# Will this change to a Trainium2 kernel pass its check?

The kernel runs 3 model parts in a row (pe, gru, lumina) on the 8 cores of one Trainium2 chip. It is written with Tile and Bass and kept as a source tree under src/, which a build step joins into one file. The check builds it, runs it in the instruction-level simulator with the race detector on, and compares the outputs with a reference. The source before the change passes.

## The change

~~~diff
--- a/src/lumina/mod.py
+++ b/src/lumina/mod.py
@@ -4,19 +4,20 @@
 from src.lumina import config as c
 AF = mybir.ActivationFunctionType
 ALU = mybir.AluOpType
-def product(nc, a, t, k, s, stream, tk):
-    pe = nc.tensor
-    stream.need(pe, tk["cond"])
-    s.ct.up(pe.transpose(a.bank_bf(2, 12), t["lvrow"][:, :], k.ident[0:12, 0:12]))
-    s.cs.wait(pe, 1)
-    for ch in range(c.K):
-        stream.need(pe, tk["w_mod"][ch // 4])
+def turn_cond(nc, a, t, k, s, stream, tk):
+    stream.need(nc.tensor, tk["cond"])
+    s.ct.up(nc.tensor.transpose(a.bank_bf(6, 12), t["lvrow"][:, :], k.ident[0:12, 0:12]))
+def product(nc, a, t, s, stream, tk, chunks):
+    s.cs.wait(nc.tensor, 1)
+    for ch in chunks:
+        stream.need(nc.tensor, tk["w_mod"][ch // 4])
         for n in range(3):
-            last = pe.matmul(a.bank(7, c.W, rows=slice(32 * n, 32 * n + 1)), lhsT=t["condb"][:, ch : ch + 1], rhs=t["w_mod"][:, ch, c.W * n : c.W * n + c.W], start=ch == 0, stop=ch == c.K - 1)
-    s.md.up(last)
+            last = nc.tensor.matmul(a.bank(7, c.W, rows=slice(32 * n, 32 * n + 1)), lhsT=t["condb"][:, ch : ch + 1], rhs=t["w_mod"][:, ch, c.W * n : c.W * n + c.W], start=ch == 0, stop=ch == c.K - 1)
+    if ch == c.K - 1:
+        s.md.up(last)
 def silu(nc, a, t, s):
     s.ct.wait(nc.scalar, 1)
-    s.cs.up(nc.scalar.activation(t["condb"][:, :], a.bank_bf(2, 12), AF.Silu))
+    s.cs.up(nc.scalar.activation(t["condb"][:, :], a.bank_bf(6, 12), AF.Silu))
 def add_bias(nc, a, t, s, stream, tk):
     s.md.wait(nc.vector, 1)
     for n in range(3):
--- a/src/pe/attention.py
+++ b/src/pe/attention.py
@@ -17,7 +17,6 @@
     if n == 0:
         s.ro.wait(nc.tensor, 12)
         s.nq.wait(nc.tensor, 3)
-        s.fr.wait(nc.tensor, 6)
         s.ht.wait(nc.tensor, 10)
     if n == 1:
         s.t1.wait(nc.tensor, 6)
--- a/src/pe/back.py
+++ b/src/pe/back.py
@@ -4,22 +4,23 @@
 from src.pe import ln_m, load, proj
 def section(tc, a, t, k, ins, stream, tk):
     nc = tc.nc
-    s = Sems(tc, "pb", own="h2 mv fin", pe="vt ct md pj fm tr", act="vec cs", dve="xa st ag fi fo hr", pool="gm bb pp px ve rs xm")
+    s = Sems(tc, "pb", own="h2 mv fin", pe="vt ct md pj fm tr", act="vec cs", dve="xa st ag fi fo hr", pool="gm bb ve rs xm")
     done = {}
     a.used.clear()
     with tc.tile_critical(name="pe_back", done=done):
         ln_m.vectors(nc, a, t, k, s, stream, tk)
-        mod.product(nc, a, t, k, s, stream, tk)
         proj.project(nc, a, t, s, "g")
         proj.project(nc, a, t, s, "e")
+        mod.turn_cond(nc, a, t, k, s, stream, tk)
+        mod.product(nc, a, t, s, stream, tk, range(6))
         ln_m.transpose(nc, a, t, k, s, "g")
         ln_m.fold_mix(nc, a, t, k, s)
+        mod.product(nc, a, t, s, stream, tk, range(6, 12))
         ln_m.transpose(nc, a, t, k, s, "e")
         ln_m.store_vectors(nc, a, t, s)
         mod.silu(nc, a, t, s)
         for own in "ge":
             ln_m.store(nc, a, t, s, nc.scalar, own)
-        mod.add_bias(nc, a, t, s, stream, tk)
         for n in range(2):
             proj.add(nc, a, t, s, "g", n)
             ln_m.stats(nc, t, s, "g", n)
@@ -32,7 +33,7 @@
         ln_m.store(nc, a, t, s, nc.vector, "g")
         ln_m.normalize(nc, t, s, "e")
         ln_m.store(nc, a, t, s, nc.vector, "e")
-        proj.prepare(nc, t, s, stream, tk)
+        mod.add_bias(nc, a, t, s, stream, tk)
         ln_m.prepare(nc, t, s)
         for own in "ge":
             ln_m.rstd(nc, t, k, s, own)
--- a/src/pe/front.py
+++ b/src/pe/front.py
@@ -16,7 +16,7 @@
 def section(tc, a, t, k, ins, stream):
     nc = tc.nc
     s = Sems(tc, "pf", own="ws fin", pe="bm tr ct pj rt nr pv st2 po fl", act="be ht cd cs qb nq vv ex",
-             dve="vec st ag hr t1 qc ro sq nk kb cl fm rc nd", pool="ve rs fr wo")
+             dve="vec st ag hr t1 qc ro sq nk kb cl fm rc nd", pool="ve rs wo pp px")
     done = {}
     a.used.clear()
     with tc.tile_critical(name="pe_front", done=done):
@@ -25,7 +25,6 @@
         tk |= load.second(nc, t, ins, stream, tk)
         for i in range(c.TILES):
             ln_a.rstd(nc, t, k, s, i)
-        qkv.frame(nc, t, s)
         for op, i in steps(PE):
             if op == "T":
                 ln_a.transpose(nc, a, t, k, s, i)
@@ -85,6 +84,7 @@
         tk["w_down"] = load.down(nc, t, ins, stream, 1)
         tk |= l_load.modulation(nc, t, ins, stream)
         proj.fold_scale(nc, t, s, stream, tk)
+        proj.prepare(nc, t, s, stream, tk)
         close(nc, a, s, done, "dve act pe pool")
     return tk
 
--- a/src/pe/ln_m.py
+++ b/src/pe/ln_m.py
@@ -79,7 +79,6 @@
             for f in range(2):
                 scale(nc, t, s, eng, 4 * f + j, t["h2T"][:, 4 * f + j, 96:160], a.bank_bf(3 - j // 2, 64, at=128 * (j % 2) + 64 * f))
 def prepare(nc, t, s):
-    s.px.wait(nc.gpsimd, 2)
     for own in "ge":
         s.bb.up(nc.gpsimd.tensor_tensor(out=t["bb_" + own][:, :], in0=bc(t, own, 2), in1=bc(t, own, 3), op=ALU.mult))
 def residual(nc, t, s):
--- a/src/pe/load.py
+++ b/src/pe/load.py
@@ -22,9 +22,9 @@
 def own_rows(nc, t, ins, pid):
     g = ins["pe_x"][c.FIRST :, :].rearrange("(t s) d -> t s d", t=c.STEPS)
     for s in range(c.STEPS):
-        nc.sync.dma_start(out=t["xo_g"][16 * s : 16 * s + 16, :], in_=g[s, bass.ds(pid * 16, 16), :])
+        nc.scalar.dma_start(out=t["xo_g"][16 * s : 16 * s + 16, :], in_=g[s, bass.ds(pid * 16, 16), :])
     for n in range(2):
-        nc.sync.dma_start(out=t["xo_e"][64 * n : 64 * n + 64, :], in_=ins["pe_x"][bass.ds(pid * 64, 64), 512 * n : 512 * n + 512])
+        nc.scalar.dma_start(out=t["xo_e"][64 * n : 64 * n + 64, :], in_=ins["pe_x"][bass.ds(pid * 64, 64), 512 * n : 512 * n + 512])
 def second(nc, t, ins, stream, tk):
     k = {}
     for ticket in tk["w"] + tk["cs"] + tk["gb"] + tk["bqk"] + [tk["bv"]]:
--- a/src/pe/out.py
+++ b/src/pe/out.py
@@ -6,7 +6,7 @@
     return [(buf[:, :], t["y_g"][:, :], "R (t i) f -> S (t R i) f", {"t": 6})]
 def sends_e(t, buf):
     return [(buf[:, :], t["y_e"][:, :], "R (n m) f -> S (R m) (n f)", {"n": 2})]
-def store(nc, bufs, out):
-    return (nc.sync.dma_start(out=out[c.FIRST :, :], in_=bufs[0][:, :]),
-            nc.sync.dma_start(out=out[0 : c.FIRST, :], in_=bufs[1][:, :]))
+def store(nc, bufs, out, here):
+    return (nc.sync.dma_start(out=out[c.FIRST :, :], in_=bufs[0][:, :], cond=here),
+            nc.sync.dma_start(out=out[0 : c.FIRST, :], in_=bufs[1][:, :], cond=here))
 
--- a/src/pe/plan.py
+++ b/src/pe/plan.py
@@ -35,6 +35,8 @@
     "V": ("D", 14336, (128, 10, 192), BF),
     "bvrow": ("D", 18176, (1, 128), BF),
     "bvraw": ("D", 18432, (1, 128), BF),
+    "tmp_g": ("D", 4096, (96, 1024), F32),
+    "tmp_e": ("D", 25600, (128, 512), F32),
     "sq0": ("D", 25600, (128, 512), BF),
     "sq1": ("D", 26624, (128, 512), BF),
     "rope_tmp": ("D", 32768, (128, 2, 512), BF),
--- a/src/pe/proj.py
+++ b/src/pe/proj.py
@@ -6,17 +6,17 @@
     return t["bc_" + own][0 : OWN[own], j, :]
 def fold_scale(nc, t, s, stream, tk):
     s.ro.wait(nc.gpsimd, 12)
-    s.fr.wait(nc.gpsimd, 6)
     stream.need(nc.gpsimd, tk["bc"][0])
     for ch in range(c.K):
         stream.need(nc.gpsimd, tk["w_o"][ch // 4])
         s.wo.up(nc.gpsimd.tensor_tensor(out=t["w_o"][:, ch, :], in0=t["w_o"][:, ch, :], in1=t["bc_g"][:, 0, :], op=ALU.mult))
 def prepare(nc, t, s, stream, tk):
     pool = nc.gpsimd
+    s.nr.wait(pool, 6)
     for ticket in tk["bc"] + tk["bc_e"]:
         stream.need(pool, ticket)
     for own in "ge":
-        tmp, xb = t["bb_" + own][:, :], t["xb_" + own][:, :]
+        tmp, xb = t["tmp_" + own][:, :], t["xb_" + own][:, :]
         s.pp.up(pool.tensor_tensor(out=tmp, in0=bc(t, own, 0), in1=bc(t, own, 1), op=ALU.mult))
         s.pp.wait(pool, s.pp.count())
         s.px.up(pool.tensor_tensor(out=xb, in0=t["xo_" + own][:, :], in1=tmp, op=ALU.add))
@@ -33,7 +33,6 @@
         s.pj.up(last)
 def add(nc, a, t, s, own, n=0):
     s.pj.wait(nc.vector, n + 1 if own == "g" else 3)
-    s.px.wait(nc.vector, 1 if own == "g" else 2)
     rows, cols = slice(0, OWN[own]), slice(512 * n, 512 * n + 512)
     xb = t["xb_" + own][:, cols]
     s.xa.up(nc.vector.tensor_tensor(out=xb, in0=a.bank(n if own == "g" else 2, rows=rows), in1=xb, op=ALU.add))
--- a/src/pe/qkv.py
+++ b/src/pe/qkv.py
@@ -6,12 +6,11 @@
 def unit(m):
     at, n = c.GROUPS[m // 2]
     return (0 if m % 2 else 1), at, n, ("QA", "QB") if m % 2 else ("KA", "KB")
-def frame(nc, t, s):
-    s.rs.wait(nc.gpsimd, c.TILES)
-    jobs = [(name, slice(half, half + 64), 0.0) for name, half in (("QA", 64), ("QB", 0), ("KA", 64), ("KB", 0))]
-    for name, rows, value in jobs + [("KA", slice(64, 65), 1.0), ("KB", slice(0, 1), 1.0)]:
-        s.fr.wait(nc.gpsimd, s.fr.count())
-        s.fr.up(nc.gpsimd.memset(t[name][rows, :], value))
+def frame(nc, t):
+    for name, half in (("QA", 64), ("QB", 0), ("KA", 64), ("KB", 0)):
+        nc.vector.memset(t[name][half : half + 64, :], 0.0)
+    for name, row in (("KA", 64), ("KB", 0)):
+        nc.vector.memset(t[name][row : row + 1, :], 1.0)
 def duplicate(nc, t, s, stream, tk, j):
     for ticket in tk["cs"][3 * j : 3 * j + 3]:
         stream.need(nc.scalar, ticket)
@@ -88,7 +87,6 @@
         s.nk.up(nc.vector.tensor_reduce(out=t["ksm"][:, m // 2 : m // 2 + 1], in_=a.bank(2 + m % 2, n), axis=mybir.AxisListType.X, op=ALU.max))
     else:
         s.nr.wait(nc.scalar, m + 1)
-        s.fr.wait(nc.scalar, 6)
         for h, name in enumerate(names):
             row = slice(64 - 64 * h, 65 - 64 * h)
             last = nc.scalar.activation(t[name][row, at : at + n], a.bank(2 + m % 2, n, rows=row), AF.Copy, scale=-c.HEAD / 2 * MARGIN)
--- a/src/schedule.py
+++ b/src/schedule.py
@@ -9,7 +9,7 @@
 from src.lumina import out as l_out
 from src.lumina.plan import EARLY as LUMINA_EARLY
 from src.lumina.plan import PLAN as LUMINA_PLAN
-from src.pe import attention_true_max, back, front, load, mlp_section
+from src.pe import attention_true_max, back, front, load, mlp_section, qkv
 from src.pe import out as pe_out
 from src.pe.plan import PLAN as PE_PLAN
 def run(tc, ins, outs):
@@ -21,15 +21,16 @@
     a.place(LUMINA_EARLY)
     a.place(GRU_PLAN)
     a.place(LUMINA_PLAN)
+    load.own_rows(nc, t, ins, nc.scalar.partition_id())
     nc.vector.memset(t["ones"][:, :], 1.0)
     nc.vector.memset(t["V"][:, :, 64:128], 1.0)
     k.early(nc)
+    qkv.frame(nc, t)
     stream = Stream(tc)
     def before_mix():
         tk = front.section(tc, a, t, k, ins, stream)
         tc.no_sync_barrier()
         attention_true_max.again(tc, a, t, k)
-        load.own_rows(nc, t, ins, pid)
         k.late(nc)
         return tk
     tk = exchange.scatter(tc, [(t["recv_g"][:, :, :], t["send_g"][:, :, :]), (t["recv_e"][:, :, :], t["send_e"][:, :, :])], body=before_mix)
@@ -45,7 +46,7 @@
     exchange.scatter(tc, [(t["lrecv"][:, :, :, :], t["lsend"][:, :, :, :])], "R p n S i -> S p n R i")
     sections.project(tc, a, t, k, stream, tk)
     arrived = exchange.gather(tc, t["lh2_all"][:, :, :, :], t["lh2_own"][:, :, :], "R p q i -> S p R q i")
-    for store in (*pe_out.store(nc, y0, outs[0]), nc.sync.dma_start(out=outs[1][:, :], in_=y1[:, :])):
+    for store in (*pe_out.store(nc, y0, outs[0], pid == 0), nc.sync.dma_start(out=outs[1][:, :], in_=y1[:, :], cond=pid == 0)):
         order.behind(tc, store, arrived, "output stores run beside lumina's MLP, not beside its exchanges")
     sections.feed_forward(tc, a, t, k, stream, tk)
     exchange.scatter(tc, [(t["lpr"][:, u, :], t[f"lps{u}"][:, :]) for u in range(2)], "R (S i) f -> S (R i) f")
~~~

## Review

The change moves proj.prepare to the front section, moves the zero frame to the vector engine before the section, and adds tmp_g and tmp_e in region D. This call asks where src/pe/plan.py places the tensors that share bytes with tmp_g and tmp_e.

~~~text
$ cat -n src/pe/plan.py | sed -n '1,80p'
1	from src.common.arena import BF, F32, I32
2	PLAN = {
3	    "x": ("A", 0, (128, 10, 1024), BF),
4	    "hT": ("A", 20480, (128, 8, 1280), BF),
5	    "wraw": ("A", 40960, (128, 3, 8, 128), BF),
6	    "wqkv": ("A", 47104, (128, 3, 8, 128), BF),
7	    "hrow0": ("A", 53248, (128, 1024), BF),
8	    "hrow1": ("A", 55296, (128, 1024), BF),
9	    "hrow2": ("D", 30720, (128, 1024), BF),
10	    "qk0": ("A", 57344, (128, 2, 1280), BF),
11	    "csrow": ("A", 62464, (128, 2, 10, 32), BF),
12	    "w_down": ("A", 0, (128, 32, 1024), BF),
13	    "w_up0": ("B", 0, (128, 8, 2048), BF),
14	    "w_up1": ("B", 32768, (128, 8, 2048), BF),
15	    "w_o": ("C", 0, (128, 8, 1024), BF),
16	    "csdup": ("D", 19456, (128, 2, 10, 128), BF),
17	    "vec": ("D", 3136, (128, 48), F32),
18	    "gain": ("D", 3328, (128, 8), F32),
19	    "bqk": ("D", 3872, (128, 2), BF),
20	    "gb_a": ("D", 3424, (128, 2, 8), BF),
21	    "mv": ("D", 3456, (128, 16, 2), F32),
22	    "rs": ("D", 3584, (128, 16), F32),
23	    "beff": ("D", 3648, (128, 4), F32),
24	    "raw": ("D", 3680, (128, 2, 12), F32),
25	    "ksm": ("D", 3776, (128, 8), F32),
26	    "fm": ("D", 3808, (128, 8), F32),
27	    "flag": ("D", 3840, (1, 1), I32),
28	    "fmx": ("D", 2912, (128, 2, 3), F32),
29	    "cosT": ("D", 4096, (128, 1280), BF),
30	    "sinT": ("D", 6656, (128, 1280), BF),
31	    "QA": ("D", 9216, (128, 1280), BF),
32	    "QB": ("D", 11776, (128, 1280), BF),
33	    "KA": ("D", 28160, (128, 1280), BF),
34	    "KB": ("D", 61440, (128, 1280), BF),
35	    "V": ("D", 14336, (128, 10, 192), BF),
36	    "bvrow": ("D", 18176, (1, 128), BF),
37	    "bvraw": ("D", 18432, (1, 128), BF),
38	    "sq0": ("D", 25600, (128, 512), BF),
39	    "sq1": ("D", 26624, (128, 512), BF),
40	    "rope_tmp": ("D", 32768, (128, 2, 512), BF),
41	    "PT": ("D", 19456, (128, 3, 1024), BF),
42	    "nmx": ("D", 27648, (128, 10, 2), BF),
43	    "rc": ("D", 30720, (128, 2, 256), F32),
44	    "cl": ("D", 32768, (128, 2, 256), F32),
45	    "send_g": ("D", 34816, (128, 8, 96), BF),
46	    "send_e": ("D", 36352, (128, 8, 64), BF),
47	    "recv_g": ("D", 37376, (128, 8, 96), BF),
48	    "recv_e": ("D", 38912, (128, 8, 64), BF),
49	    "xo_g": ("D", 39936, (96, 1024), BF),
50	    "xo_e": ("D", 41984, (128, 512), BF),
51	    "bc_g": ("D", 43008, (128, 4, 1024), BF),
52	    "bc_e": ("D", 51200, (128, 4, 512), BF),
53	    "xb_g": ("D", 55296, (96, 1024), F32),
54	    "xb_e": ("D", 59392, (128, 512), F32),
55	    "h2T": ("D", 61440, (128, 8, 160), BF),
56	    "ones": ("D", 64000, (128, 128), BF),
57	    "vrow": ("D", 64256, (48, 128), BF),
58	    "hid": ("D", 4096, (128, 32, 160), BF),
59	    "bb_g": ("D", 19456, (96, 1024), F32),
60	    "bb_e": ("D", 23552, (128, 512), F32),
61	    "h2_g": ("D", 25600, (96, 1024), BF),
62	    "h2_e": ("D", 27648, (128, 512), BF),
63	    "y_g": ("D", 28672, (96, 1024), BF),
64	    "y_e": ("D", 30720, (128, 512), BF),
65	}
~~~

The plan places tmp_g at D 4096, where cosT and sinT lie. This call asks which ticks and waits qkv sets around rotation.

~~~text
$ cat -n src/pe/qkv.py | sed -n '1,80p'
1	from concourse import mybir
2	from src.common import rope
3	from src.pe import config as c
4	AF = mybir.ActivationFunctionType
5	ALU = mybir.AluOpType
6	def unit(m):
7	    at, n = c.GROUPS[m // 2]
8	    return (0 if m % 2 else 1), at, n, ("QA", "QB") if m % 2 else ("KA", "KB")
9	def frame(nc, t, s):
10	    s.rs.wait(nc.gpsimd, c.TILES)
11	    jobs = [(name, slice(half, half + 64), 0.0) for name, half in (("QA", 64), ("QB", 0), ("KA", 64), ("KB", 0))]
12	    for name, rows, value in jobs + [("KA", slice(64, 65), 1.0), ("KB", slice(0, 1), 1.0)]:
13	        s.fr.wait(nc.gpsimd, s.fr.count())
14	        s.fr.up(nc.gpsimd.memset(t[name][rows, :], value))
15	def duplicate(nc, t, s, stream, tk, j):
16	    for ticket in tk["cs"][3 * j : 3 * j + 3]:
17	        stream.need(nc.scalar, ticket)
18	    for h in range(2):
19	        s.cd.up(rope.duplicate(nc, t["csrow"], t["csdup"], c.TILES, j, h))
20	def block(x):
21	    return x // 3, *((0, 4, 0), (512, 4, 4), (1024, 2, 8))[x % 3]
22	def table_block(nc, a, t, k, s, x):
23	    j, at, w, tile = block(x)
24	    s.cd.wait(nc.tensor, 2 * j + 2)
25	    s.cs.wait(nc.tensor, x - 1)
26	    for n in range(w):
27	        last = rope.transpose(nc, t["csdup"], j, tile + n, w, n, k.ident, a.bank(4 + x % 2, 128 * w))
28	    s.ct.up(last)
29	def store_block(nc, a, t, s, x):
30	    j, at, w, _ = block(x)
31	    s.ct.wait(nc.scalar, x + 1)
32	    s.cs.up(nc.scalar.copy(t[("cosT", "sinT")[j]][:, at : at + 128 * w], a.bank(4 + x % 2, 128 * w)))
33	def project(nc, a, t, s, m):
34	    col, at, n, _ = unit(m)
35	    s.ws.wait(nc.tensor, 8)
36	    s.ht.wait(nc.tensor, (at + n) // 128)
37	    s.nk.wait(nc.tensor, (m - 2) // 2 + 1 if m > 1 and m % 2 == 0 else 0)
38	    s.nq.wait(nc.tensor, (m - 2) // 2 + 1 if m > 1 and m % 2 else 0)
39	    ps = a.bank(2 + m % 2, n)
40	    for ch in range(c.K):
41	        last = nc.tensor.matmul(ps, lhsT=t["wqkv"][:, col, ch, :], rhs=t["hT"][:, ch, at : at + n], start=ch == 0, stop=ch == c.K - 1)
42	    s.pj.up(last)
43	def add_bias(nc, a, t, s, m):
44	    col, at, n, _ = unit(m)
45	    s.be.wait(nc.scalar, 2)
46	    s.pj.wait(nc.scalar, m + 1)
47	    s.qb.up(nc.scalar.activation(t["qk0"][:, col, at : at + n], a.bank(2 + m % 2, n), AF.Identity, bias=t["beff"][:, col : col + 1]))
48	def rotate(nc, a, t, k, s, m):
49	    col, at, n, _ = unit(m)
50	    s.qb.wait(nc.tensor, m + 1)
51	    s.cs.wait(nc.tensor, 6)
52	    s.t1.wait(nc.tensor, m - 1)
53	    s.rt.up(nc.tensor.matmul(a.bank(4 + m % 2, n), lhsT=k.rot, rhs=t["qk0"][:, col, at : at + n], start=True, stop=True))
54	def combine(nc, a, t, s, m):
55	    col, at, n, names = unit(m)
56	    cols = slice(at, at + n)
57	    q, tmp = t["qk0"][:, col, cols], t["rope_tmp"][:, m % 2, 0:n]
58	    s.cs.wait(nc.vector, 6)
59	    s.rt.wait(nc.vector, m + 1)
60	    s.t1.up(nc.vector.tensor_tensor(out=tmp, in0=a.bank(4 + m % 2, n), in1=t["sinT"][:, cols], op=ALU.mult))
61	    s.qc.up(nc.vector.tensor_tensor(out=q, in0=q, in1=t["cosT"][:, cols], op=ALU.mult))
62	    s.qc.wait(nc.vector, m + 1)
63	    for h, name in enumerate(names):
64	        rows = slice(64 * h, 64 * h + 64)
65	        s.ro.up(nc.vector.tensor_tensor(out=t[name][rows, cols], in0=q[rows], in1=tmp[rows], op=ALU.add))
66	MARGIN = 1 + 1 / 64
67	def square(nc, t, s, m):
68	    col, at, n, _ = unit(m)
69	    q = t["qk0"][:, col, at : at + n]
70	    s.qb.wait(nc.vector, m + 1)
71	    s.nr.wait(nc.vector, m - 1)
72	    s.sq.up(nc.vector.tensor_tensor(out=t[f"sq{m % 2}"][:, 0:n], in0=q, in1=q, op=ALU.mult))
73	def norms(nc, a, t, k, s, m):
74	    col, _, n, _ = unit(m)
75	    s.sq.wait(nc.tensor, m + 1)
76	    rhs = t[f"sq{m % 2}"][:, 0:n]
77	    if col:
78	        last = nc.tensor.matmul(a.bank(2 + m % 2, n), lhsT=k.head_mean, rhs=rhs, start=True, stop=True)
79	    else:
80	        for h in range(2):
~~~

In qkv.py combine reads sinT and cosT before it ticks ro. The early placement of tensors goes through Arena. This call asks how src/common/arena.py allots memory, views and PSUM banks, and what used holds.

~~~text
$ cat -n src/common/arena.py | sed -n '1,80p'
1	from concourse import mybir
2	BF = mybir.dt.bfloat16
3	F32 = mybir.dt.float32
4	I32 = mybir.dt.int32
5	SIZE = {BF: 2, F32: 4, I32: 4}
6	REGIONS = {"A": (0, 65536), "B": (65536, 65536), "C": (131072, 16384), "D": (147456, 65344)}
7	TOTAL = 212800
8	BANK = 512
9	class Tensors(dict):
10	    def __init__(self, used):
11	        super().__init__()
12	        self.used = used
13	    def __getitem__(self, name):
14	        self.used.add(name)
15	        return super().__getitem__(name)
16	class Arena:
17	    def __init__(self, nc):
18	        self.nc = nc
19	        base = -(-nc.sbuf_base // 32) * 32
20	        self.slab = nc.alloc_sbuf_tensor("arena_slab", [128, TOTAL], mybir.dt.uint8)
21	        self.base = base
22	        self.pairs = [nc.alloc_psum_tensor(f"banks{2 * i}{2 * i + 1}", [128, 2 * BANK], F32) for i in range(4)]
23	        self.used = set()
24	        self.t = Tensors(self.used)
25	    def place(self, plan):
26	        for name, (region, offset, shape, dtype) in plan.items():
27	            start, room = REGIONS[region]
28	            size = SIZE[dtype]
29	            for n in shape[1:]:
30	                size *= n
31	            assert offset % 32 == 0 and offset + size <= room, (name, offset, size, room)
32	            assert name not in self.t, name
33	            self.t[name] = self.nc.alloc_sbuf_tensor_at(name, list(shape), dtype, offset=self.base + start + offset)
34	        return self.t
35	    def bank(self, i, cols=BANK, rows=slice(0, 128), at=0):
36	        start = BANK * (i % 2) + at
37	        assert start + cols <= 2 * BANK
38	        self.used.add(i // 2)
39	        return self.pairs[i // 2][rows, start : start + cols]
40	    def bank_bf(self, i, cols=2 * BANK, rows=slice(0, 128), at=0):
41	        return self.bank(i, cols // 2, rows, at // 2).bitcast(BF)
42	    def whole(self, *names):
43	        out = []
44	        for n in names:
45	            x = self.pairs[n] if isinstance(n, int) else dict.__getitem__(self.t, n)
46	            out.append(x[tuple(slice(None) for _ in x.shape)])
47	        return out
48	    def touched(self, *but):
49	        names = [n for n in self.used if n not in but]
50	        return self.whole(*sorted(names, key=str))
~~~

The Sems lists name owner engines, and the section's counts depend on them. This call asks how src/common/sems.py allots the counts and ends a section in close.

~~~text
$ cat -n src/common/sems.py | sed -n '1,80p'
1	ENGINES = {"pe": "tensor", "act": "scalar", "dve": "vector", "pool": "gpsimd"}
2	class Sem:
3	    def __init__(self, tc, name):
4	        self.sem = tc.alloc_semaphore(name)
5	        self.n = self.base = 0
6	        self.seen = {}
7	    def rebase(self):
8	        self.base = self.n
9	        return self
10	    def count(self):
11	        return self.n - self.base
12	    def up(self, inst, by=1):
13	        inst.then_inc(self.sem, by)
14	        self.n += by
15	        return self.count()
16	    def wait(self, engine, value):
17	        key = str(engine.engine)
18	        value += self.base
19	        if value > self.base and value > self.seen.get(key, 0):
20	            engine.wait_ge(self.sem, value)
21	            self.seen[key] = value
22	class Sems:
23	    banks = {}
24	    def __init__(self, tc, section, own="", **by_engine):
25	        for name in own.split():
26	            setattr(self, name, Sem(tc, f"{section}_{name}"))
27	        for engine, names in by_engine.items():
28	            bank = self.banks.setdefault((id(tc), engine), [])
29	            for i, name in enumerate(names.split()):
30	                if i == len(bank):
31	                    bank.append(Sem(tc, f"{engine}_{i}"))
32	                assert not hasattr(self, name), name
33	                setattr(self, name, bank[i].rebase())
34	def close(nc, a, s, done, engines, early=(), dram=()):
35	    for sem, names in early:
36	        done[(sem.sem, sem.n)] = a.whole(*names)
37	    for e in engines.split():
38	        s.fin.up(getattr(nc, ENGINES[e]).drain(fusable=True))
39	    done[(s.fin.sem, s.fin.n)] = a.touched(*[n for _, names in early for n in names]) + list(dram)
~~~

Sems named by engine share one hardware semaphore per engine and position, counted on from its base, those under own belong to the section, and close drains the engines it is given. Hazards to weigh: tmp_g against cosT and sinT, xo before its load, PSUM bank 6, and the md order. This call asks what back.py runs on each engine.

~~~text
$ cat -n src/pe/back.py | sed -n '1,70p'
1	from src.common.sems import Sems, close
2	from src.lumina import load as l_load
3	from src.lumina import mod
4	from src.pe import ln_m, load, proj
5	def section(tc, a, t, k, ins, stream, tk):
6	    nc = tc.nc
7	    s = Sems(tc, "pb", own="h2 mv fin", pe="vt ct md pj fm tr", act="vec cs", dve="xa st ag fi fo hr", pool="gm bb pp px ve rs xm")
8	    done = {}
9	    a.used.clear()
10	    with tc.tile_critical(name="pe_back", done=done):
11	        ln_m.vectors(nc, a, t, k, s, stream, tk)
12	        mod.product(nc, a, t, k, s, stream, tk)
13	        proj.project(nc, a, t, s, "g")
14	        proj.project(nc, a, t, s, "e")
15	        ln_m.transpose(nc, a, t, k, s, "g")
16	        ln_m.fold_mix(nc, a, t, k, s)
17	        ln_m.transpose(nc, a, t, k, s, "e")
18	        ln_m.store_vectors(nc, a, t, s)
19	        mod.silu(nc, a, t, s)
20	        for own in "ge":
21	            ln_m.store(nc, a, t, s, nc.scalar, own)
22	        mod.add_bias(nc, a, t, s, stream, tk)
23	        for n in range(2):
24	            proj.add(nc, a, t, s, "g", n)
25	            ln_m.stats(nc, t, s, "g", n)
26	        ln_m.aggregate(nc, t, s, "g")
27	        proj.add(nc, a, t, s, "e")
28	        ln_m.stats(nc, t, s, "e")
29	        ln_m.aggregate(nc, t, s, "e")
30	        ln_m.normalize(nc, t, s, "g")
31	        ln_m.fold_out(nc, a, t, s)
32	        ln_m.store(nc, a, t, s, nc.vector, "g")
33	        ln_m.normalize(nc, t, s, "e")
34	        ln_m.store(nc, a, t, s, nc.vector, "e")
35	        proj.prepare(nc, t, s, stream, tk)
36	        ln_m.prepare(nc, t, s)
37	        for own in "ge":
38	            ln_m.rstd(nc, t, k, s, own)
39	        s.pj.wait(nc.gpsimd, 3)
40	        s.gm.up(nc.gpsimd.memset(t["gh0"][:, :], 0.0))
41	        ln_m.residual(nc, t, s)
42	        s.md.wait(nc.sync, 1)
43	        tk["w_down"] = load.down(nc, t, ins, stream, 0) + tk["w_down"]
44	        s.pj.wait(nc.sync, 3)
45	        tk |= l_load.projections(nc, t, ins, stream)
46	        s.gm.wait(nc.sync, 1)
47	        s.bb.wait(nc.sync, 2)
48	        close(nc, a, s, done, "dve act pe pool", [(s.mv, ["modv"]), (s.h2, ["h2T", 0, 3])])
~~~

The transposes and the folded mix run on PE beside the modulation product in bank 7 and turn_cond in bank 6. This call asks which banks and tensors src/pe/ln_m.py reads and writes, and with which waits.

~~~text
$ cat -n src/pe/ln_m.py | sed -n '1,80p'
1	from concourse import mybir
2	from src.common import norm
3	from src.pe import config as c
4	from src.pe.proj import OWN, bc
5	AF = mybir.ActivationFunctionType
6	ALU = mybir.AluOpType
7	SLOT = {"g": 10, "e": 11}
8	def vectors(nc, a, t, k, s, stream, tk):
9	    for ticket in tk["vec"]:
10	        stream.need(nc.tensor, ticket)
11	    s.vt.up(nc.tensor.transpose(a.bank_bf(3, 48, at=64), t["vrow"][:, :], k.ident[0:48, 0:48]))
12	def store_vectors(nc, a, t, s):
13	    s.vt.wait(nc.scalar, 1)
14	    s.vec.up(nc.scalar.copy(t["vec"][:, :], a.bank_bf(3, 48, at=64)))
15	def mv(t, own):
16	    return t["mv"][0 : OWN[own], SLOT[own], :]
17	def rs(t, own):
18	    return t["rs"][0 : OWN[own], SLOT[own] : SLOT[own] + 1]
19	def stats(nc, t, s, own, n=0):
20	    s.xa.wait(nc.vector, n + 1 if own == "g" else 3)
21	    raw = t["raw"][0 : OWN[own], SLOT[own] - 10, 6 * n : 6 * n + 6]
22	    s.st.up(nc.vector.bn_stats(out=raw, in_=t["xb_" + own][:, 512 * n : 512 * n + 512]))
23	def aggregate(nc, t, s, own):
24	    parts = 2 if own == "g" else 1
25	    s.st.wait(nc.vector, 2 if own == "g" else 3)
26	    s.ag.up(nc.vector.bn_aggr(out=mv(t, own), in_=t["raw"][0 : OWN[own], SLOT[own] - 10, 0 : 6 * parts]))
27	    if own == "e":
28	        s.ag.wait(nc.vector, 2)
29	        s.fi.up(norm.fold_in(nc, mv(t, "e")))
30	def fold_mix(nc, a, t, k, s):
31	    s.fi.wait(nc.tensor, 1)
32	    s.fm.up(norm.fold_mix(nc, a.bank(3, 2), k.mix2, mv(t, "e")))
33	def fold_out(nc, a, t, s):
34	    s.fm.wait(nc.vector, 1)
35	    s.fo.up(nc.vector.tensor_copy(mv(t, "e"), a.bank(3, 2)))
36	    s.fo.wait(nc.vector, 1)
37	    s.fo.up(norm.fold_out(nc, mv(t, "e")))
38	def rstd(nc, t, k, s, own):
39	    if own == "g":
40	        s.ag.wait(nc.gpsimd, 1)
41	    else:
42	        s.fo.wait(nc.gpsimd, 2)
43	    s.rs.up(norm.rstd(nc, mv(t, own)[:, 1:2], rs(t, own), k.mhalf[0 : OWN[own], 0:1], c.EPS, s.ve, 1.0 if own == "g" else -1.0))
44	def normalize(nc, t, s, own):
45	    s.rs.wait(nc.vector, 1 if own == "g" else 2)
46	    s.hr.up(norm.normalize(nc, t["h2_" + own][:, :], t["xb_" + own][:, :], mv(t, own)[:, 0:1], rs(t, own)))
47	def transpose(nc, a, t, k, s, own):
48	    h = t["h2_" + own]
49	    if own == "g":
50	        s.hr.wait(nc.tensor, 1)
51	        for ch in range(c.K):
52	            ps = a.bank_bf(4 + ch // 5, 96, at=128 * (ch % 5))
53	            last = nc.tensor.transpose(ps, h[:, 128 * ch : 128 * ch + 128], k.ident[0:96, 0:96])
54	            if ch in (4, 7):
55	                s.tr.up(last)
56	    else:
57	        s.hr.wait(nc.tensor, 2)
58	        s.fo.wait(nc.tensor, 1)
59	        for j in range(4):
60	            last = nc.tensor.transpose(a.bank_bf(3 - j // 2, 128, at=128 * (j % 2)), h[:, 128 * j : 128 * j + 128], k.ident)
61	            if j % 2:
62	                s.tr.up(last)
63	def scale(nc, t, s, eng, ch, out, ps):
64	    g, b = t["vec"][:, ch : ch + 1], t["vec"][:, 8 + ch : 9 + ch]
65	    if eng is nc.scalar:
66	        s.h2.up(eng.activation(out, ps, AF.Identity, bias=b, scale=g))
67	    else:
68	        s.h2.up(eng.tensor_scalar(out, ps, g, b, ALU.mult, ALU.add))
69	def store(nc, a, t, s, eng, own):
70	    on_act = eng is nc.scalar
71	    s.vec.wait(eng, 1)
72	    if own == "g":
73	        s.tr.wait(eng, 2 if on_act else 1)
74	        for ch in range(5, 8) if on_act else range(5):
75	            scale(nc, t, s, eng, ch, t["h2T"][:, ch, 0:96], a.bank_bf(4 + ch // 5, 96, at=128 * (ch % 5)))
76	    else:
77	        s.tr.wait(eng, 4 if on_act else 3)
78	        for j in range(2, 4) if on_act else range(2):
79	            for f in range(2):
80	                scale(nc, t, s, eng, 4 * f + j, t["h2T"][:, 4 * f + j, 96:160], a.bank_bf(3 - j // 2, 64, at=128 * (j % 2) + 64 * f))
~~~

The diff splits product into two parts and shifts the transpose to bank 6. This call asks what else src/lumina/mod.py does with the product, its bias and condb.

~~~text
$ cat -n src/lumina/mod.py | sed -n '1,60p'
1	from concourse import mybir
2	from src.common import exchange
3	from src.common.arena import F32
4	from src.lumina import config as c
5	AF = mybir.ActivationFunctionType
6	ALU = mybir.AluOpType
7	def product(nc, a, t, k, s, stream, tk):
8	    pe = nc.tensor
9	    stream.need(pe, tk["cond"])
10	    s.ct.up(pe.transpose(a.bank_bf(2, 12), t["lvrow"][:, :], k.ident[0:12, 0:12]))
11	    s.cs.wait(pe, 1)
12	    for ch in range(c.K):
13	        stream.need(pe, tk["w_mod"][ch // 4])
14	        for n in range(3):
15	            last = pe.matmul(a.bank(7, c.W, rows=slice(32 * n, 32 * n + 1)), lhsT=t["condb"][:, ch : ch + 1], rhs=t["w_mod"][:, ch, c.W * n : c.W * n + c.W], start=ch == 0, stop=ch == c.K - 1)
16	    s.md.up(last)
17	def silu(nc, a, t, s):
18	    s.ct.wait(nc.scalar, 1)
19	    s.cs.up(nc.scalar.activation(t["condb"][:, :], a.bank_bf(2, 12), AF.Silu))
20	def add_bias(nc, a, t, s, stream, tk):
21	    s.md.wait(nc.vector, 1)
22	    for n in range(3):
23	        row = slice(32 * n, 32 * n + 1)
24	        stream.need(nc.vector, tk["b_mod"][n])
25	        s.mv.up(nc.vector.tensor_tensor(out=t["modv"][row, :], in0=a.bank(7, c.W, rows=row), in1=t["bmod"][row, :], op=ALU.add))
26	def gather(tc, t):
27	    every = tc.nc.dram_tensor("mod_all", [8, 3, c.W], F32)
28	    exchange.gather(tc, every[:, :, :], t["modv"][0:65:32, :], "R p f -> S R p f")
29	    return every[:, :, :]
30	def columns(nc, a, t, k, s, stream, ticket):
31	    stream.need(nc.tensor, ticket)
32	    s.mt.up(nc.tensor.transpose(a.bank(5, 72), t["modrow"][:, :], k.ident32[0:72, 0:72]))
33	def store_columns(nc, a, t, s):
34	    s.mt.wait(nc.vector, 1)
35	    ps = a.bank(5, 72)
36	    nc.vector.tensor_copy(t["modT"][:, :], ps)
37	    nc.vector.tensor_copy(t["modb"][:, :], ps)
38	    s.mc.up(nc.vector.tensor_scalar(t["scaleT"][:, :], ps, 1.0, None, ALU.add))
~~~

back.py line 48 releases h2T and pairs 0 and 3 on the h2 count; pair 3 holds banks 6 and 7, and add_bias reads bank 7, now after the vector stores that raise h2. This call asks which banks and tensors src/pe/mlp_section.py uses first, and what it declares.

~~~text
$ cat -n src/pe/mlp_section.py | sed -n '1,80p'
1	from src.common.sems import Sems, close
2	from src.gru import drive
3	from src.gru import load as gru_load
4	from src.lumina import fold, mod, tables
5	from src.lumina import load as l_load
6	from src.pe import mlp
7	def section(tc, a, t, k, ins, stream, tk, every):
8	    nc = tc.nc
9	    s = Sems(tc, "pm", own="ge y fin", pe="mt gt bt lt up dn", act="ld", dve="mc bs lf lw lc fy se")
10	    done = {}
11	    a.used.clear()
12	    with tc.tile_critical(name="pe_mlp", done=done):
13	        tk |= gru_load.small(nc, t, ins, stream)
14	        row = stream.load(nc.sync, t["modrow"][:, :], every.rearrange("r o (c p) -> (r o c) p", p=128))
15	        s.up.wait(nc.sync, mlp.M // 2)
16	        tk |= gru_load.w_in(nc, t, ins, stream)
17	        s.up.wait(nc.sync, mlp.M)
18	        tk |= gru_load.weights(nc, t, ins, stream)
19	        s.lw.wait(nc.sync, 1)
20	        s.bt.wait(nc.sync, 1)
21	        tk |= l_load.mlp_down(nc, t, ins, stream)
22	        for m in range(mlp.M):
23	            mlp.up(nc, a, t, s, stream, tk, m)
24	            if m == 16:
25	                tables.transpose(nc, a, t, k, s)
26	                fold.head_vectors(nc, a, t, k, s, stream, tk)
27	                mod.columns(nc, a, t, k, s, stream, row)
28	            if m == 20:
29	                fold.biases(nc, a, t, s, stream, tk)
30	        for n in range(2):
31	            mlp.down_g(nc, a, t, s, stream, tk, n)
32	        for m in range(mlp.M):
33	            mlp.gelu(nc, a, t, s, m)
34	            if m == 8:
35	                tables.duplicate(nc, t, s, stream, tk)
36	        tables.store(nc, a, t, s)
37	        mod.store_columns(nc, a, t, s)
38	        fold.store(nc, a, t, s)
39	        fold.projections(nc, t, s, stream, tk)
40	        drive.selectors(nc, t, k, s)
41	        for n in range(2):
42	            mlp.finish(nc, a, t, s, "g", n)
43	        close(nc, a, s, done, "dve act pe", [(s.ge, ["hid", 0, 3]), (s.y, ["y_g"])], [every])
~~~

The count h2 releases pair 3 before add_bias is proved done. The section's first PE work is mlp.up, whose banks and waits decide whether bank 7 is written early. This call asks what src/pe/mlp.py writes and waits on.

~~~text
$ cat -n src/pe/mlp.py | sed -n '1,50p'
1	from concourse import mybir
2	from src.pe import config as c
3	from src.pe.proj import OWN, bc
4	AF = mybir.ActivationFunctionType
5	ALU = mybir.AluOpType
6	M = c.HIDDEN // 128
7	UP_BANKS = (6, 7, 0, 1)
8	LATE = 16
9	ORDER = tuple(range(LATE, M)) + tuple(range(LATE))
10	def up(nc, a, t, s, stream, tk, m):
11	    pe = nc.tensor
12	    half, at = m // 16, 128 * (m % 16)
13	    if m % 16 == 0:
14	        for ticket in tk["w_up", half]:
15	            stream.need(pe, ticket)
16	    s.ge.wait(pe, m - 3)
17	    ps = a.bank(UP_BANKS[m % 4], 160)
18	    for ch in range(c.K):
19	        last = pe.matmul(ps, lhsT=t[f"w_up{half}"][:, ch, at : at + 128], rhs=t["h2T"][:, ch, :], start=ch == 0, stop=ch == c.K - 1)
20	    s.up.up(last)
21	def gelu(nc, a, t, s, m):
22	    s.up.wait(nc.scalar, m + 1)
23	    s.ge.up(nc.scalar.activation(t["hid"][:, m, :], a.bank(UP_BANKS[m % 4], 160), AF.Gelu_apprx_tanh, bias=t["vec"][:, 16 + m : 17 + m]))
24	def down_g(nc, a, t, s, stream, tk, n):
25	    for i, m in enumerate(ORDER):
26	        s.ge.wait(nc.tensor, m + 1)
27	        stream.need(nc.tensor, tk["w_down"][m // 4])
28	        last = nc.tensor.matmul(a.bank(2 + n, rows=slice(0, 96)), lhsT=t["hid"][:, m, 0:96], rhs=t["w_down"][:, m, 512 * n : 512 * n + 512], start=i == 0, stop=i == M - 1)
29	    s.dn.up(last)
30	def down_e(nc, a, t, i):
31	    m = ORDER[i]
32	    for n in range(2):
33	        last = nc.tensor.matmul(a.bank(6, rows=slice(64 * n, 64 * n + 64)), lhsT=t["hid"][:, m, 96:160], rhs=t["w_down"][:, m, 512 * n : 512 * n + 512], start=i == 0, stop=i == M - 1)
34	    return last
35	def finish(nc, a, t, s, own, n=0):
36	    rows, cols = slice(0, OWN[own]), slice(512 * n, 512 * n + 512)
37	    if own == "g":
38	        s.dn.wait(nc.vector, n + 1)
39	    tmp = t["bb_" + own][:, cols]
40	    s.fy.up(nc.vector.tensor_tensor(out=tmp, in0=a.bank(2 + n if own == "g" else 6, rows=rows), in1=bc(t, own, 2)[:, cols], op=ALU.mult))
41	    s.fy.wait(nc.vector, s.fy.count())
42	    s.y.up(nc.vector.tensor_tensor(out=t["y_" + own][:, cols], in0=t["xb_" + own][:, cols], in1=tmp, op=ALU.add))
~~~

mlp.up writes banks 6 and 7 first, and those lie in pair 3, released on h2; the effect depends on tile_critical. This call asks where docs/ describe how entry waits and done tiles are applied.

~~~text
$ grep -rnE 'done=|`done`|tile_critical' docs
(library or docs, not printed)
~~~

The grep pointed to docs/trainium-docs/programming-models/02-tile.md lines 118 to 160, the page on critical sections. This call asks whether a section with done makes each engine wait for a tile at entry or before its first access, and what a left-out access costs.

~~~text
$ cat -n docs/trainium-docs/programming-models/02-tile.md | sed -n '114,164p'
(library or docs, not printed)
~~~

With done, a later instruction that depends on what the section did with a listed tile is made to wait for the value listed for that tile, so mlp.up waits on h2 for pair 3 and add_bias follows the last vector h2 tick. This call asks whether exchange.py holds every engine during mod.gather.

~~~text
$ grep -rnE 'def |barrier|tc\.collective|nc\.(tensor|vector|sync|scalar|gpsimd)|hold|cond|add_.*dep|wait' src/common/exchange.py
2:def nothing():
4:def scatter(tc, pairs, pattern="R p S f -> S p R f", body=nothing):
5:    with tc.collective(replica_groups=ALL, shared_outs=[r for r, _ in pairs], sems=len(pairs)) as cc:
9:            cc.wait_inc(sem, n, acquire=[recv])
11:def gather(tc, recv, send, pattern="R p f -> S p R f", hold=False, body=nothing):
12:    with tc.collective(replica_groups=ALL, shared_outs=[recv], sems=1) as cc:
15:        return cc.wait_inc(cc.sems[0], n, acquire=[recv], block_collective=hold)
16:def publish(tc, sends, wholes, stream="outputs"):
17:    with tc.collective(replica_groups=ALL, shared_outs=wholes, sems=1, stream=stream) as cc:
21:        cc.wait_inc(cc.sems[0], n, acquire=wholes)
~~~

Pair 3 is still keyed on h2 and exchange.py shows no PE instruction or barrier. The hazard that weighs most stays pair 3, released on h2 while add_bias may still read bank 7. This call asks how the check of the changed kernel ends.

## Verdict

1. The change moves the zero frame and proj.prepare earlier, splits the modulation product, moves add_bias behind the vector engine's stores, and makes three output stores conditional.
2. tmp_g (D 4096) overlays cosT and sinT. fold_scale, ahead of prepare, waits ro 12 on gpsimd, two ticks a unit, after combine has read both. Closed.
3. xo is loaded outside the section, so Tile adds the wait; xb is listed under fin in close. Closed.
4. turn_cond and silu use bank 6; no back-section line read uses it otherwise. The cs wait precedes fold_mix, so bank 3 has been copied. No cycle was found in PE, ACT and DVE order. Closed.
5. back.py line 48 releases h2T and pairs 0 and 3 on the final h2 count. Before, add_bias read bank 7 ahead of the vector stores that raise h2. Now it reads bank 7 after the last of them, and mv releases modv alone.
6. mlp.up uses UP_BANKS 6, 7, 0, 1 and reads h2T and w_up0. Tile makes it wait for the listed h2 value, not mv. Its second unit overwrites bank 7 while add_bias may read it. ge gives no wait at m = 1, and exchange.py shows no barrier. This fires.

Forecast: data race.

## The check

~~~text
tile_stack_pe_gru_lumina.py: 46 modules, 2040 lines
E   concourse.bass_interp.WorkerRaceCondition: Worker process crashed during simulation: 1 (exit code 1), 2 (exit code 1), 3 (exit code 1), 4 (exit code 1), 5 (exit code 1), 6 (exit code 1), 7 (exit code 1), 8 (exit code 1)
E   Worker 1 raised bass_rust.PsumBankConflict: PSUM bank conflict (core 0): PE WRITE(banks67) and the earlier DVE READ(banks67) both use PSUM bank 7, partitions 0-31, and nothing orders them: the earlier instruction is DVE instruction #169 and engine PE is only synchronized with DVE instructions through #168. Two engines may not access one 2048-byte PSUM bank within the same 32-partition quadrant at the same time, reads included and whether or not their bytes overlap (here partitions 0-0 on DVE and 0-127 on PE): the bank is one single-ported RAM per partition and the hardware does not arbitrate. On trn2 the NEFF runs to completion and NRT reports TRAINIUM_NC_ERROR_TYPE_PSUM_COLLISION (NRT_EXEC_COMPLETED_WITH_ERR, code 1004), a colliding read can return corrupted data and a colliding Activation or DVE write is mostly dropped; measured for every pairing of a PE write, an Activation read or write and a DVE read or write in one block, clean across quadrants and across banks. Order the two with a semaphore wait, or put them on different banks. (neuron-cc's scheduler fences such pairs, in
E   Prior Instruction I-2016 : DVE TensorTensor wait:S[load_SP_7]>=64 out=[dt.float32@timed_kernel/modv_173_set:[[384, 1], [1, 384]]] in=[dt.float32@banks67_set+512:[[1024, 1], [1, 384]], dt.bfloat16@timed_kernel/bmod_174_set:[[384, 1], [1, 384]]] op=AluOpType.add  update:S[pb_mv]++1 layer=timed_kernel
E   Current Instruction I-2142 :  PE Matmult out=[dt.float32@banks67_set+512:[[1024, 128], [1, 160]]] in=[dt.bfloat16@timed_kernel/h2T_162_set:[[1280, 128], [1, 160]], dt.bfloat16@timed_kernel/w_up0_118_set+128:[[16384, 128], [1, 128]]] start_tensor_calc=True stop_tensor_calc=False tile_size=(128, 128) tile_position=(0, 0)  layer=timed_kernel
E   Prior READ AP: PhysicalAccessPattern(ap=[[1024, 1], [1, 384]], offset=512, dtype=dt.float32, dynamic_ap_info=None, memref='banks67', memsetref='banks67_set', shape_register=None, bass_ap=None)
E   Current WRITE AP: PhysicalAccessPattern(ap=[[1024, 128], [1, 160]], offset=512, dtype=dt.float32, dynamic_ap_info=None, memref='banks67', memsetref='banks67_set', shape_register=None, bass_ap=None)
E   Prior Instruction Traceback:
E     File "test_sim_stack_pe_gru_lumina.py", line 1161, in test_tile_stack_pe_gru_lumina
E       _rtest()
E     File "test_sim_stack_pe_gru_lumina.py", line 867, in test_tile_stack_pe_gru_lumina
E       _ret = tile_stack_pe_gru_lumina_kernel(tc, ins, outs)
E     File "src/main.py:8, in tile_stack_pe_gru_lumina_kernel
E       schedule__run(tc, ins, outs)
E     File "src/schedule.py:37, in schedule__run
E       pe_back__section(tc, a, t, k, ins, stream, tk)
E     File "src/pe/back.py:36, in pe_back__section
E       lumina_mod__add_bias(nc, a, t, s, stream, tk)
E     File "src/lumina/mod.py:26, in lumina_mod__add_bias
E       s.mv.up(nc.vector.tensor_tensor(out=t["modv"][row, :], in0=a.bank(7, lumina_config__W, rows=row), in1=t["bmod"][row, :], op=lumina_mod__ALU.add))
E   Current Instruction Traceback:
E     File "test_sim_stack_pe_gru_lumina.py", line 1161, in test_tile_stack_pe_gru_lumina
E       _rtest()
E     File "test_sim_stack_pe_gru_lumina.py", line 867, in test_tile_stack_pe_gru_lumina
E       _ret = tile_stack_pe_gru_lumina_kernel(tc, ins, outs)
E     File "src/main.py:8, in tile_stack_pe_gru_lumina_kernel
E       schedule__run(tc, ins, outs)
E     File "src/schedule.py:39, in schedule__run
E       pe_mlp_section__section(tc, a, t, k, ins, stream, tk, every)
E     File "src/pe/mlp_section.py:23, in pe_mlp_section__section
E       pe_mlp__up(nc, a, t, s, stream, tk, m)
E     File "src/pe/mlp.py:19, in pe_mlp__up
E       last = pe.matmul(ps, lhsT=t[f"w_up{half}"][:, ch, at : at + 128], rhs=t["h2T"][:, ch, :], start=ch == 0, stop=ch == pe_config__K - 1)
E   (The other workers' errors are in this exception's `raised`, and on stderr.)
1 failed
~~~

## Finding the cause

The check ended in a PSUM bank conflict between add_bias and mlp.up on bank 7, as step 6 of the trace set out. This call asks for the exact text of the section's end in the changed src/pe/back.py.

~~~text
$ cat -n src/pe/back.py | sed -n '5,52p'
5	def section(tc, a, t, k, ins, stream, tk):
6	    nc = tc.nc
7	    s = Sems(tc, "pb", own="h2 mv fin", pe="vt ct md pj fm tr", act="vec cs", dve="xa st ag fi fo hr", pool="gm bb ve rs xm")
8	    done = {}
9	    a.used.clear()
10	    with tc.tile_critical(name="pe_back", done=done):
11	        ln_m.vectors(nc, a, t, k, s, stream, tk)
12	        proj.project(nc, a, t, s, "g")
13	        proj.project(nc, a, t, s, "e")
14	        mod.turn_cond(nc, a, t, k, s, stream, tk)
15	        mod.product(nc, a, t, s, stream, tk, range(6))
16	        ln_m.transpose(nc, a, t, k, s, "g")
17	        ln_m.fold_mix(nc, a, t, k, s)
18	        mod.product(nc, a, t, s, stream, tk, range(6, 12))
19	        ln_m.transpose(nc, a, t, k, s, "e")
20	        ln_m.store_vectors(nc, a, t, s)
21	        mod.silu(nc, a, t, s)
22	        for own in "ge":
23	            ln_m.store(nc, a, t, s, nc.scalar, own)
24	        for n in range(2):
25	            proj.add(nc, a, t, s, "g", n)
26	            ln_m.stats(nc, t, s, "g", n)
27	        ln_m.aggregate(nc, t, s, "g")
28	        proj.add(nc, a, t, s, "e")
29	        ln_m.stats(nc, t, s, "e")
30	        ln_m.aggregate(nc, t, s, "e")
31	        ln_m.normalize(nc, t, s, "g")
32	        ln_m.fold_out(nc, a, t, s)
33	        ln_m.store(nc, a, t, s, nc.vector, "g")
34	        ln_m.normalize(nc, t, s, "e")
35	        ln_m.store(nc, a, t, s, nc.vector, "e")
36	        mod.add_bias(nc, a, t, s, stream, tk)
37	        ln_m.prepare(nc, t, s)
38	        for own in "ge":
39	            ln_m.rstd(nc, t, k, s, own)
40	        s.pj.wait(nc.gpsimd, 3)
41	        s.gm.up(nc.gpsimd.memset(t["gh0"][:, :], 0.0))
42	        ln_m.residual(nc, t, s)
43	        s.md.wait(nc.sync, 1)
44	        tk["w_down"] = load.down(nc, t, ins, stream, 0) + tk["w_down"]
45	        s.pj.wait(nc.sync, 3)
46	        tk |= l_load.projections(nc, t, ins, stream)
47	        s.gm.wait(nc.sync, 1)
48	        s.bb.wait(nc.sync, 2)
49	        close(nc, a, s, done, "dve act pe pool", [(s.mv, ["modv"]), (s.h2, ["h2T", 0, 3])])
~~~

The read showed line 49 closing the section with modv under mv and pair 3 under h2 alone, with add_bias on line 36 behind the last vector store. This patch asks whether listing pair 3 under mv instead of h2 orders mlp.up behind add_bias.

The message names a PE write and an earlier DVE read of PSUM bank 7 that nothing orders: the matmul of src/pe/mlp.py line 19 and the tensor_tensor of add_bias in src/lumina/mod.py line 26. The change moved add_bias from ahead of the vector adds and stores to src/pe/back.py line 36, behind the last vector store. The close on line 49 tells Tile that pair 3, banks 6 and 7, is finished when h2 reaches its final count. Before the move, the vector stores that raise h2 came after add_bias, so h2 covered its reads. Now h2 can be complete while add_bias still reads bank 7, and mv, the count of its three reads, releases modv alone. The second mlp.up unit then overwrites bank 7.

~~~diff
--- a/src/pe/back.py
+++ b/src/pe/back.py
@@ -46,5 +46,5 @@
         tk |= l_load.projections(nc, t, ins, stream)
         s.gm.wait(nc.sync, 1)
         s.bb.wait(nc.sync, 2)
-        close(nc, a, s, done, "dve act pe pool", [(s.mv, ["modv"]), (s.h2, ["h2T", 0, 3])])
+        close(nc, a, s, done, "dve act pe pool", [(s.mv, ["modv", 3]), (s.h2, ["h2T", 0])])
 
~~~

The bank 7 conflict should disappear, since pair 3 is then released by mv after the three reads of add_bias, and no printed line of the back section uses banks 6 and 7 after them. The check will likely pass; the conditional stores are the point least covered by lines that were read.

~~~text
tile_stack_pe_gru_lumina.py: 46 modules, 2040 lines
Relative error of output 0 in the simulator: 3.132e-03
Relative error of output 1 in the simulator: 4.552e-03
Relative error of output 2 in the simulator: 4.995e-03
1 passed
~~~

## Why

The change moves add_bias in src/pe/back.py behind the last vector store. add_bias reads PSUM bank 7, part of pair 3, but close still listed pair 3 under h2. Before the move, the vector stores that raise h2 followed those reads, so its final count covered them; afterwards h2 could be complete without them, and mv, raised by the reads, was listed for modv alone. The second up unit of src/pe/mlp.py writes bank 7: the check reported a PsumBankConflict, with PE synchronized with DVE only through instruction #168 and the read being #169. The patch only moved pair 3 from h2 to mv, and the check passed.

In these runs, the check passed where the count listed for pair 3 could complete only with or after add_bias's reads, and failed where it could complete before them.

Read before the verdict: src/pe/plan.py:1-80, src/pe/qkv.py:1-80, src/common/arena.py:1-80, src/common/sems.py:1-80, src/pe/back.py:1-70, src/pe/ln_m.py:1-80, src/lumina/mod.py:1-60, src/pe/mlp_section.py:1-80, src/pe/mlp.py:1-50, docs/trainium-docs/programming-models/02-tile.md:114-164.
